# Will this change to a Trainium2 kernel pass its check?

The kernel runs 3 model parts in a row (loftr, citri, dsdec) on the 8 cores of one Trainium2 chip. It is written with Tile and Bass and kept as a source tree under src/, which a build step joins into one file. The check builds it, runs it in the instruction-level simulator with the race detector on, and compares the outputs with a reference. The source before the change passes.

## The change

~~~diff
--- a/src/loftr/load.py
+++ b/src/loftr/load.py
@@ -18,7 +18,7 @@
     consts.edges(k, sp, pid)
     consts.rows(sp, k.small.loftr, a.vr1b, [ins["loftr_" + v] for v in ("g_m", "b_m", "b_mup", "b_mdown")])
     sp.wait_ge(k.small.values, 32)
-    stream.run(k, WQ, weights(k, "w_q", "w_o"))
+    stream.run(k, WQ, weights(k, "w_q"))
     consts.rows(act, k.small.gains, a.vr1, [ins["loftr_g_a"], ins["loftr_b_a"]])
     act.preload_act_table_set("natural_log_exp_and_others")
     act.wait_ge(k.dve, 2)
--- a/src/loftr/plan.py
+++ b/src/loftr/plan.py
@@ -1,6 +1,6 @@
 WQ, WO, WMUP, WMDOWN = 0, 1, 2, 6
 STATE = (
-    "ident ones5 ones10 ones11 e0 eps edge x vr1 vr1b brow vc1 xh st1 mv1 rs1 hT neg ek kk vv qT sn sd wk wv wq wo vr2 vr2b "
+    "ident ones5 ones10 ones11 e0 eps edge x vr1 vr1b brow vc1 xh st1 mv1 rs1 hT neg ek kk vv qT sn sd wk wv wq vr2 vr2b "
 )
 DENSE = (
     "ident eps edge vr2 vr2b gl lat0 lat1 lat2 lat3 latT0 latT1 latT2 wuk wq3 sall sn sd qT neg mixT brow wo x1b ones5 mu1 c1 c1q rs2 h2 gb1 vc1 wmup hid1 wmdown y0c y0o "
--- a/src/schedule.py
+++ b/src/schedule.py
@@ -65,7 +65,7 @@
     with section(k, "dense", "4567", plan1.DENSE + plan2.DENSE, ("begun", 1, "h3 y0r"), ("norm3", 1, "wup", "0123")):
         k.nc.sync.wait_ge(k.dve, n.dve)
         n = mlp.bias(k, n)
-        stream.run(k, plan1.WMUP, [*(x for w in load.weights(k, "w_mup", "w_mdown") for x in stream.pieces(w)), *(load3.cache(k, b) for b in range(2))])
+        stream.run(k, plan1.WO, [*load.weights(k, "w_o"), *(x for w in load.weights(k, "w_mup", "w_mdown") for x in stream.pieces(w)), *(load3.cache(k, b) for b in range(2))])
         n = load2.taps(k, n)
         n = conv.diagonals(k, n, range(8))
         n = down.begin(k, n)
@@ -78,20 +78,19 @@
             return cache.turned(k, n, 1, late[1])
         n = mlp.norm(k, n, *between(k, 0, (3, 4, 0, 0)), more)
         n = mlp.up(k, n)
-        n = x = cache.copied(k, n, 1, late[1], late[0], alone=True)
+        n = cache.copied(k, n, 1, late[1], late[0], alone=True)
         vectors.vectors(k)
         n = vectors.turn(k, n)
         n = mlp.down(k, n)
-        k.nc.tensor.wait_ge(k.dve, x.dve)
-        n = norm2.bias(k, load2.columns(k, vectors.columns(k, n, 7), 0))
         stream.run(k, plan2.WUP, [*load2.up(k), *(load3.cache(k, b) for b in range(2, 4))])
         stream.run(k, plan2.WDOWN, load2.second(k, o.pe))
         stream.run(k, plan3.WUK, [load3.keys(k), *load3.queries(k)])
         down.bias(k)
         n, ready = conv.edges(k, n)
+        n = load2.columns(k, vectors.columns(k, n, 2), 3)
         n = conv.run(k, n, ready)
         c = n.pe
-        n = vectors.blank(k, n)
+        n = norm2.bias(k, vectors.blank(k, n))
         k.nc.gpsimd.nop().then_inc(k.mark.begun, 1)
         pe, one, two = [], ((4, 6, n.act + 5, 0),), []
         def fill(i, n):
~~~

## Review

The change moves the w_o load from the WQ stream to the dense section, drops wo from STATE, removes a tensor wait on the vector count and moves norm2.bias. This read asks how src/schedule.py orders these calls.

~~~text
$ cat -n src/schedule.py | sed -n '1,80p'
1	from src.citri import conv, down, gate, pair, up
2	from src.citri import load as load2
3	from src.citri import norm as norm2
4	from src.citri import out as out2
5	from src.citri import plan as plan2
6	from src.common import consts, rows, stream
7	from src.common.kernel import START
8	from src.common.sections import close, section, solo
9	from src.dsdec import cache, context, final, latent, scores, vectors, weights
10	from src.dsdec import down as down3
11	from src.dsdec import load as load3
12	from src.dsdec import mlp as mlp3
13	from src.dsdec import oproj as oproj3
14	from src.dsdec import plan as plan3
15	from src.dsdec import query as query3
16	from src.loftr import kv, load, mlp, norm, oproj, out, query, state
17	from src.loftr import plan as plan1
18	def first(k):
19	    with section(k, "state", "01234567", plan1.STATE, ("state", 4, "ssend")):
20	        load.start(k)
21	        n = consts.fixed(k, START)
22	        n = kv.counts(k, state.blank(k, n))
23	        k.nc.tensor.wait_ge(k.dve, 1)
24	        consts.warm(k, 3, 38)
25	        n = g = norm.gains(k, n)
26	        consts.warm(k, 3, 8)
27	        n = s = norm.stats(k, n, 0)
28	        n = r = norm.rows(k, n, 0, s.act)
29	        consts.warm(k, 3, 24)
30	        n, ready = norm.blocks(k, n, 0, r.pe, g.act)
31	        n = s = norm.stats(k, n, 1)
32	        n = p = kv.first(k, n, 0, ready)
33	        n = u = norm.rows(k, n, 1, s.act)
34	        n = m = kv.low(k, n, 0, p.pe)
35	        n, ready = norm.blocks(k, n, 1, u.pe, g.act)
36	        n = e = kv.power(k, n, 0, m.dve)
37	        k.nc.tensor.wait_ge(k.pool, 3)
38	        n = p = kv.second(k, n, 0, ready)
39	        n = m = kv.low(k, n, 1, p.pe)
40	        n = kv.keys(k, n, 0, e.act)
41	        n = p = kv.first(k, n, 1)
42	        n = e = kv.power(k, n, 1, m.dve)
43	        n = kv.values(k, n, 0, p.pe)
44	        n = p = kv.second(k, n, 1)
45	        f = n
46	        n = kv.keys(k, n, 1, e.act)
47	        n = kv.values(k, n, 1, p.pe)
48	        consts.warm(k, 5, 4)
49	        kv.state(k, f, 0, k.mark.state)
50	        n = kv.state(k, n, 1, k.mark.state)
51	        n = query.project(k, n)
52	        n = load.columns(k, n)
53	        n = oproj.begin(k, n)
54	        n = consts.means(k, n)
55	        close(k, n, "state")
56	    return n
57	def between(k, b, bank):
58	    before = []
59	    def wait(n):
60	        before.append(n.pe)
61	        return cache.turned(k, n, b, (bank,))
62	    return wait, lambda n: cache.copied(k, n, b, (bank,), before[0], alone=True)
63	def second(k, n):
64	    a = k.a
65	    with section(k, "dense", "4567", plan1.DENSE + plan2.DENSE, ("begun", 1, "h3 y0r"), ("norm3", 1, "wup", "0123")):
66	        k.nc.sync.wait_ge(k.dve, n.dve)
67	        n = mlp.bias(k, n)
68	        stream.run(k, plan1.WMUP, [*(x for w in load.weights(k, "w_mup", "w_mdown") for x in stream.pieces(w)), *(load3.cache(k, b) for b in range(2))])
69	        n = load2.taps(k, n)
70	        n = conv.diagonals(k, n, range(8))
71	        n = down.begin(k, n)
72	        n = state.total(k, n)
73	        n = query.mix(k, n)
74	        n = o = oproj.run(k, n)
75	        late = []
76	        def more(n):
77	            late.extend((n.pe, ((0, 7, n.act - 1, 0),)))
78	            return cache.turned(k, n, 1, late[1])
79	        n = mlp.norm(k, n, *between(k, 0, (3, 4, 0, 0)), more)
80	        n = mlp.up(k, n)
~~~

The lines show state and dense sections, with oproj.begin at line 53 inside state and the stream at line 68 in dense. This search asks where wo, WQ, WO and the column helpers are used across src/.

~~~text
$ grep -rnE '\bwo\b|\bWQ\b|\bWO\b|\bWMUP\b|w_o\b|k\.sums|WMDOWN|WUP\b|def (columns|bias|run|weights|begin|pieces|copied|turned|turn|vectors|blank|edges|section|close|solo)\(' src
src/citri/down.py:8:def begin(k, n):
src/citri/down.py:14:def bias(k):
src/citri/norm.py:4:def run(k, n, pe, fill):
src/citri/norm.py:25:def bias(k, n):
src/citri/plan.py:1:WUP, WDOWN, WSQ, WEX = 12, 16, 17, 23
src/citri/conv.py:12:def edges(k, n):
src/citri/conv.py:25:def run(k, n, ready):
src/citri/up.py:3:from src.citri.plan import WUP
src/citri/up.py:7:def run(k, n, own, dve=0, free=(), between=None):
src/citri/up.py:16:        ready = [[(k.dve, dve - 7 + i), stream.landed(k, WUP + b // 4)] if own and o == 0 else [] for i, b in enumerate(ORDER)]
src/citri/load.py:10:def vectors(k):
src/citri/load.py:16:def columns(k, n, bank):
src/citri/out.py:1:def turn(k, n, dve, mark):
src/main.py:6:    columns = {"dsdec_" + n: (None, CORES) for n in ("w_q", "w_kv", "w_o", "w_gate", "w_up", "w_down")}
src/schedule.py:68:        stream.run(k, plan1.WMUP, [*(x for w in load.weights(k, "w_mup", "w_mdown") for x in stream.pieces(w)), *(load3.cache(k, b) for b in range(2))])
src/schedule.py:87:        stream.run(k, plan2.WUP, [*load2.up(k), *(load3.cache(k, b) for b in range(2, 4))])
src/schedule.py:125:        n = vectors.gains(k, n, k.a.wq3, 0, 384, *(stream.landed(k, plan3.WQ + i) for i in range(stream.PIECES)))
src/schedule.py:199:def run(k):
src/common/arena.py:48:W1 = [("wk", [128, 4, 512], BF), ("wv", [128, 4, 512], BF), ("wq", [128, 4, 512], BF), ("wo", [128, 4, 512], BF)]
src/common/sections.py:2:def section(k, name, banks, names, *ready):
src/common/sections.py:5:def solo(k, mark, *tensors):
src/common/sections.py:7:def close(k, n, name):
src/common/stream.py:2:def run(k, first, loads):
src/common/stream.py:11:def pieces(load):
src/common/consts.py:26:def edges(k, engine, pid):
src/common/consts.py:43:def turn(k, n, rows, count, bank, out):
src/common/transposes.py:1:def turn(k, bank, pieces):
src/common/softmax.py:6:def bias(k, n, apart, stats, scale):
src/loftr/query.py:4:from src.loftr.plan import WQ
src/loftr/query.py:9:    stream.wait(nc.tensor, k, WQ)
src/loftr/kv.py:6:def weights(k, i):
src/loftr/mlp.py:4:from src.loftr.plan import WMDOWN, WMUP
src/loftr/mlp.py:25:def bias(k, n):
src/loftr/mlp.py:31:    stream.wait(nc.tensor, k, WMUP, stream.PIECES)
src/loftr/mlp.py:45:    stream.wait(nc.tensor, k, WMDOWN, stream.PIECES)
src/loftr/state.py:4:def blank(k, n):
src/loftr/plan.py:1:WQ, WO, WMUP, WMDOWN = 0, 1, 2, 6
src/loftr/plan.py:3:    "ident ones5 ones10 ones11 e0 eps edge x vr1 vr1b brow vc1 xh st1 mv1 rs1 hT neg ek kk vv qT sn sd wk wv wq wo vr2 vr2b "
src/loftr/plan.py:6:    "ident eps edge vr2 vr2b gl lat0 lat1 lat2 lat3 latT0 latT1 latT2 wuk wq3 sall sn sd qT neg mixT brow wo x1b ones5 mu1 c1 c1q rs2 h2 gb1 vc1 wmup hid1 wmdown y0c y0o "
src/loftr/load.py:4:from src.loftr.plan import WQ
(69 lines in all)
~~~

The listing, cut at 40 of 69 lines, showed wo placed in W1 of arena.py line 48 and in both plans, and the column helper in citri/load.py line 16. This read asks what surrounds the moved norm2.bias and load2.columns in the old order.

~~~text
$ cat -n src/schedule.py | sed -n '79,130p'
79	        n = mlp.norm(k, n, *between(k, 0, (3, 4, 0, 0)), more)
80	        n = mlp.up(k, n)
81	        n = x = cache.copied(k, n, 1, late[1], late[0], alone=True)
82	        vectors.vectors(k)
83	        n = vectors.turn(k, n)
84	        n = mlp.down(k, n)
85	        k.nc.tensor.wait_ge(k.dve, x.dve)
86	        n = norm2.bias(k, load2.columns(k, vectors.columns(k, n, 7), 0))
87	        stream.run(k, plan2.WUP, [*load2.up(k), *(load3.cache(k, b) for b in range(2, 4))])
88	        stream.run(k, plan2.WDOWN, load2.second(k, o.pe))
89	        stream.run(k, plan3.WUK, [load3.keys(k), *load3.queries(k)])
90	        down.bias(k)
91	        n, ready = conv.edges(k, n)
92	        n = conv.run(k, n, ready)
93	        c = n.pe
94	        n = vectors.blank(k, n)
95	        k.nc.gpsimd.nop().then_inc(k.mark.begun, 1)
96	        pe, one, two = [], ((4, 6, n.act + 5, 0),), []
97	        def fill(i, n):
98	            pe.append(n.pe)
99	            if i == 0:
100	                return out.copy(k, out.turn(k, n), n.pe + 2, (0,))
101	            if i == 1:
102	                return cache.turned(k, n, 2, one)
103	            if i == 2:
104	                n = cache.copied(k, n, 2, one, pe[1], alone=True)
105	                two.append((7, 4, 0, n.dve))
106	                return n
107	            k.nc.scalar.wait_ge(k.act, n.act)
108	            k.nc.scalar.nop().then_inc(k.mark.norm3, 1)
109	            k.nc.scalar.preload_act_table_set("gelu_apprx_tanh_and_others")
110	            return out.copy(k, cache.turned(k, n, 3, two), pe[0] + 2, (1, 2))
111	        n = norm2.run(k, n, c, fill)
112	        k.nc.vector.wait_ge(k.dve, n.dve)
113	        k.nc.vector.nop().then_inc(k.mark.h3, 1)
114	        k.nc.scalar.wait_ge(k.act, n.act)
115	        k.nc.scalar.nop().then_inc(k.mark.y0r, 1)
116	        close(k, n, "dense")
117	    k.tc.no_sync_barrier()
118	    return n, pe[3], two
119	def half(k, n, pe, two):
120	    with section(k, "pair", "01237", plan2.PAIR, ("gate", 3, "e2s psend", "45")):
121	        n = vectors.pad(k, n, k.a.wgate)
122	        dve = n.dve
123	        n = cache.copied(k, n, 3, two, pe)
124	        n = up.run(k, n, True, dve)
125	        n = vectors.gains(k, n, k.a.wq3, 0, 384, *(stream.landed(k, plan3.WQ + i) for i in range(stream.PIECES)))
126	        before = n.act
127	        stream.behind(k, 1)
128	        stream.run(k, plan2.WEX, [load2.excite(k)])
129	        load3.latent(k)
130	        n = up.run(k, n, False, free=[before - 3 + b for b in range(4)], between=down.rows(k, n, before))
~~~

The earlier read stopped at line 80 of schedule.py and the arena listing names wo at line 48. This read asks which offsets the arena gives wo, wmup and their neighbours.

~~~text
$ cat -n src/common/arena.py | sed -n '1,80p'
1	from src.common.ops import BF, F32
2	BASE, END = 16640, 229344
3	BANKS = 8
4	def lay(base, *items):
5	    out = {}
6	    for name, shape, dtype in items:
7	        size = 4 if dtype == F32 else 2
8	        for n in shape[1:]:
9	            size *= n
10	        out[name] = (base, shape, dtype)
11	        base += -(-size // 32) * 32
12	    return out, base
13	CONST = [
14	    ("ident", [128, 128], BF), ("ones5", [128, 128], BF), ("ones10", [128, 128], BF), ("ones11", [128, 128], BF),
15	    ("e0", [128, 184], BF), ("edge", [128, 4], F32), ("eps", [128, 4], F32), ("brow", [128, 4, 512], BF),
16	    ("vr1", [8, 128], BF), ("vr1b", [20, 128], BF), ("vc1", [128, 28], F32), ("vr2", [88, 128], BF), ("vr2b", [57, 128], BF), ("vc2", [128, 145], F32),
17	    ("vr3", [36, 128], BF), ("vc3", [128, 36], F32), ("turn", [64, 64], BF),
18	    ("whose", [96, 2, 6], BF), ("cs", [64, 2], F32), ("csb", [64, 2], BF),
19	]
20	ACT1 = [
21	    ("x", [128, 2, 512], BF), ("xh", [128, 2, 512], BF), ("st1", [128, 2, 6], F32), ("mv1", [128, 2, 2], F32), ("rs1", [128, 2], F32),
22	    ("hT", [128, 4, 192], BF), ("neg", [128, 2, 512], F32), ("ek", [128, 2, 512], BF), ("kk", [128, 2, 512], BF), ("vv", [128, 2, 4, 129], BF),
23	    ("ssend", [128, 4, 65], BF), ("sall", [128, 8, 260], BF), ("sn", [128, 4, 128], BF), ("sd", [128, 4, 128], BF),
24	    ("qT", [128, 4, 184], BF), ("mixT", [128, 4, 184], BF), ("x1b", [128, 4, 184], BF), ("c1", [128, 4, 184], BF), ("c1q", [128, 4, 184], BF),
25	    ("mu1", [128, 184], F32), ("rs2", [128, 184], F32), ("h2", [128, 4, 185], BF), ("gb1", [128, 8], F32), ("hid1", [128, 8, 184], BF),
26	]
27	KEEP = [("y0c", [128, 4, 184], BF), ("y0o", [128, 4, 128], BF), ("y0r", [128, 2, 512], BF)]
28	ACT2 = [
29	    ("ub", [128, 8, 128], BF), ("c2", [128, 8, 128], BF), ("c2q", [128, 8, 128], BF), ("mu2", [128, 128], F32), ("rs3", [128, 128], F32),
30	    ("h3", [128, 8, 129], BF), ("gb2", [128, 8], F32), ("h3p", [128, 8, 129], BF),
31	    ("hid2", [128, 8, 2, 132], BF), ("pat", [128, 14], BF), ("precv", [128, 8, 128], BF), ("yT", [128, 8, 128], BF), ("ysb", [128, 8], BF),
32	    ("e2s", [128, 121], BF), ("e2r", [128, 8, 121], BF), ("sq", [128, 4], F32), ("sqb", [128, 1], BF), ("gl", [128, 3, 8], F32),
33	    ("y1T", [128, 8, 128], BF), ("y1r", [128, 1024], BF),
34	]
35	ACT3 = [
36	    ("x3f", [128, 8, 48], F32), ("x3", [128, 8, 48], BF), ("x3q", [128, 8, 48], BF), ("r3", [128, 48], F32), ("r3c", [48, 1], F32),
37	    ("qn", [128, 2, 48], BF), ("qr", [64, 2, 48], BF), ("qs", [128, 8, 10, 6], BF), ("qall", [128, 8, 10, 6], BF), ("qpad", [128, 5, 6, 32], BF),
38	    ("kvs", [48, 72], BF), ("kvall", [6, 8, 72], BF), ("latn", [6, 512], BF), ("lsq", [128, 24], BF), ("newg", [128, 4, 6], F32), ("lrs", [128, 6], F32), ("krt", [64, 6], BF),
39	    ("newT", [128, 5, 6], BF), ("P", [96, 2, 512], BF), ("smx", [96, 2, 6], F32), ("sown", [96, 2, 3], F32), ("snew", [96, 2], F32), ("dg", [96, 2, 96], BF), ("PT", [128, 2, 4, 96], BF), ("pn", [96, 2, 6], BF), ("PTn", [6, 2, 96], BF), ("ctxT", [128, 4, 96], BF),
40	    ("y2T", [128, 16, 48], BF), *((f"y2r{q}", [48, 512], BF) for q in range(4)), ("rotT", [64, 6, 512], BF),
41	]
42	PSEND = [("psend", [128, 8, 128], BF)]
43	ACT3B = [
44	    ("mixs", [128, 16, 6], BF), ("mixall", [128, 8, 96], BF), ("os", [128, 2, 48], BF), ("oall", [128, 8, 96], BF),
45	    ("xn", [128, 16, 48], F32), ("xnq", [128, 16, 48], BF), ("xg2", [128, 16, 48], BF), ("r4", [128, 48], F32),
46	    ("gt", [128, 3, 48], F32), ("tt", [128, 3, 48], F32), ("ut", [128, 3, 48], F32), ("hid3", [128, 3, 48], BF), ("fs", [128, 96], BF),
47	]
48	W1 = [("wk", [128, 4, 512], BF), ("wv", [128, 4, 512], BF), ("wq", [128, 4, 512], BF), ("wo", [128, 4, 512], BF)]
49	W1B = [("wdown", [128, 8, 1024], BF)]
50	W1C = [("wupg", [128, 16, 384], BF)]
51	W2 = [("wmup", [128, 4, 1024], BF), ("wmdown", [128, 8, 512], BF)]
52	W2B = [("wgate", [128, 16, 384], BF), ("hidall", [128, 8, 144], BF), ("fall", [128, 8, 96], BF)]
53	W3 = [("wup", [128, 8, 1024], BF)]
54	W3B = [(f"wuv{b}", [128, 2048], BF) for b in range(4)]
55	W4 = [(f"latT{b}", [128, 4, 512], BF) for b in range(3)]
56	DIAG = [("diag", [128, 8, 11, 128], BF)]
57	DIAGB = [*((f"latT{b}", [128, 4, 512], BF) for b in range(3, 6)), ("wo3", [128, 16, 256], BF)]
58	LATE = [("wdown3", [128, 24, 256], BF)]
59	OWN = [("wq3", [128, 16, 384], BF), ("wsq", [128, 8, 128], BF), ("wex", [128, 1024], BF), *((f"lat{b}", [128, 4, 512], BF) for b in range(6)),
60	       ("rot", [128, 6, 4, 64], BF),
61	       ("wkv", [128, 16, 72], BF), ("wuk", [128, 4, 2, 128], BF), ("wukT", [128, 2, 512], BF)]
62	def plan():
63	    spots, marks = {}, {}
64	    def put(mark, base, items, room=None):
65	        got, end = lay(base, *items)
66	        assert room is None or end <= base + room, (mark, end - base, room)
67	        spots.update(got)
68	        marks[mark] = end
69	        return end
70	    a = put("const", BASE, CONST)
71	    b = max(put("act1", a, ACT1), put("act3", a, ACT3))
72	    c = put("keep", b, KEEP)
73	    d = put("act2", c, ACT2)
74	    put("psend", spots["c2"][0], PSEND, 2048)
75	    put("act3b", c, ACT3B, 12832)
76	    e = put("w1", d, W1)
77	    put("w1b", d, W1B, e - d)
78	    put("w1c", d, W1C, e - d)
79	    f = put("w2", e, W2)
80	    put("w2b", e, W2B, f - e)
~~~

The arena lines show wo as the fourth W1 item and wdown of W1B starting at the same base; schedule.py lines 85 to 94 show the removed wait and the moved helpers. This read asks which banks and columns conv.edges and conv.run use.

~~~text
$ cat -n src/citri/conv.py | sed -n '1,70p'
1	from src.citri.config import CONV_N, FIRST, ORDER, OWN_IN, OWN_OUT, TAPS
2	from src.common.ops import OP, spread
3	from src.common.gemm import product
4	BANKS = (0, 1, 7)
5	def diagonals(k, n, blocks):
6	    k.nc.gpsimd.wait_ge(k.act, n.act)
7	    for b in blocks:
8	        taps = k.a.vc2[:, 0:88].rearrange("p (j b) -> p j b", b=8)[:, :, b]
9	        k.nc.gpsimd.affine_select(out=k.a.diag[:, b], in_=spread(taps, 2, 128), compare_op=OP.is_equal, fill=0.0, base=0,
10	                                  pattern=[[0, TAPS], [-1, 128]], channel_multiplier=1).then_inc(k.pool, 1)
11	    return n._replace(pool=n.pool + len(blocks))
12	def edges(k, n):
13	    nc, a = k.nc, k.a
14	    early, late = (128, 6, 2), (122, 6, 3)
15	    for engine, sem, h, (first, m, e) in ((nc.gpsimd, k.pool, 0, early), (nc.gpsimd, k.pool, 0, late), (nc.vector, k.dve, 1, early), (nc.gpsimd, k.pool, 1, late)):
16	        cols = a.y0c[:, 2 * h:2 * h + 2, first:first + m]
17	        engine.wait_ge(*((k.act, n.act) if h else (k.dve, n.dve)))
18	        engine.tensor_scalar(cols, cols, a.edge[:, e:e + 1], None, OP.mult).then_inc(sem, 1)
19	    at = 0
20	    for first, m in OWN_IN:
21	        nc.gpsimd.tensor_copy(a.y0o[:, :, at:at + m], a.y0c[:, :, first:first + m]).then_inc(k.pool, 1)
22	        at += m
23	    ready = (((k.pool, n.pool + 2),), ((k.pool, n.pool + 3), (k.dve, n.dve + 1)))
24	    return n._replace(dve=n.dve + 1, pool=n.pool + 5), ready
25	def run(k, n, ready):
26	    nc, a = k.nc, k.a
27	    for s, b in enumerate(ORDER):
28	        for sem, value in ready[s // 4] if s % 4 == 0 else ():
29	            nc.tensor.wait_ge(sem, value)
30	        out = a.f32(BANKS[s // 3])[:, (s % 3) * CONV_N:(s % 3 + 1) * CONV_N]
31	        ins = product(k, out, ((a.diag[:, b, j, :], a.y0c[:, b % 4, FIRST + j:FIRST + j + CONV_N]) for j in range(TAPS)))
32	        if s in (2, 5, 7):
33	            ins.then_inc(k.pe, 1)
34	            n = n._replace(pe=n.pe + 1)
35	    return n
36	def parts(a, i):
37	    out, at, m = [], 0, (3, 3, 2)[i]
38	    bank = a.f32(BANKS[i])[:, 0:m * CONV_N].rearrange("p (b c) -> p b c", b=m)
39	    for first, n in OWN_OUT:
40	        out.append((bank[:, :, first:first + n], slice(3 * i, 3 * i + m), slice(at, at + n), m))
41	        at += n
42	    return out
~~~

The lines so far do not show the stream's count rules, nor what columns, bias and oproj wait for. This search asks for the waits and vector columns across src/citri.

~~~text
$ grep -rnE 'load.py:|vc2|vr[23]|def |stream\.|columns|gb2' src/citri
src/citri/down.py:8:def begin(k, n):
src/citri/down.py:14:def bias(k):
src/citri/down.py:16:def rows(k, n, act):
src/citri/down.py:19:    def piece(i):
src/citri/down.py:24:    def between(o):
src/citri/down.py:26:            stream.wait(nc.tensor, k, WDOWN)
src/citri/down.py:37:def partial(k, n, blocks, act):
src/citri/down.py:45:        bias = a.vc2[:, at:at + 1]
src/citri/down.py:53:def own(k, n, blocks):
src/citri/down.py:60:def scaled(k, n, pe):
src/citri/down.py:65:def received(k, n):
src/citri/down.py:71:def gated(k, n, act):
src/citri/norm.py:4:def run(k, n, pe, fill):
src/citri/norm.py:24:    return norms.scale(k, n, act, a.c2, a.rs3[:], a.h3, 128, a.vc2, [VEC["g_a"] + b for b in ORDER])
src/citri/norm.py:25:def bias(k, n):
src/citri/norm.py:27:    bias = k.a.vc2[:, VEC["b_a"]:VEC["b_a"] + 8].rearrange("p (h q) -> p q h", h=2)
src/citri/gate.py:8:def sums(k, n, mark):
src/citri/gate.py:18:def squeeze(k, n, mark):
src/citri/gate.py:20:    stream.wait(nc.tensor, k, WSQ)
src/citri/gate.py:27:def gather(k):
src/citri/gate.py:29:def excite(k, n, more):
src/citri/gate.py:33:    nc.scalar.activation(out=a.sqb[:], in_=a.sq[:, 0:1], func=AF.Relu, scale=1 / 1024, bias=a.vc2[:, VEC["b_sq"]:VEC["b_sq"] + 1]).then_inc(k.act, 1)
src/citri/gate.py:39:    stream.wait(nc.tensor, k, WEX)
src/citri/gate.py:45:    nc.vector.tensor_tensor(a.gl[:, 1, :], a.f32(4)[:, 0:8], a.vc2[:, VEC["b_ex"]:VEC["b_ex"] + 8], OP.add).then_inc(k.dve, 1)
src/citri/gate.py:52:def forward(k, n):
src/citri/plan.py:3:    "ones10 vc2 diag wdown wsq vr3 vc3 csb cs turn ub mu2 c2 c2q rs3 pat qs qpad whose "
src/citri/plan.py:6:    "brow pat y0o gb2 h3 h3p hid2 vc2 wup wdown wsq ysb wgate latT3 vc3 wq3 wkv wex "
src/citri/conv.py:5:def diagonals(k, n, blocks):
src/citri/conv.py:8:        taps = k.a.vc2[:, 0:88].rearrange("p (j b) -> p j b", b=8)[:, :, b]
src/citri/conv.py:12:def edges(k, n):
src/citri/conv.py:25:def run(k, n, ready):
src/citri/conv.py:36:def parts(a, i):
src/citri/up.py:7:def run(k, n, own, dve=0, free=(), between=None):
src/citri/up.py:16:        ready = [[(k.dve, dve - 7 + i), stream.landed(k, WUP + b // 4)] if own and o == 0 else [] for i, b in enumerate(ORDER)]
src/citri/up.py:21:            nc.vector.tensor_tensor(a.gb2[:, o:o + 1], out[:, 128:129], a.vc2[:, at:at + 1], OP.add).then_inc(k.dve, 1)
src/citri/up.py:25:            nc.scalar.activation(out=a.hid2[:, o, j, 0:128], in_=out[:, 0:128], func=AF.Gelu_apprx_tanh, bias=a.gb2[:, o:o + 1],
src/citri/load.py:2:def up(k):
src/citri/load.py:5:def second(k, o):
src/citri/load.py:8:def excite(k):
src/citri/load.py:10:def vectors(k):
(50 lines in all)
~~~

conv.py line 4 names banks 0, 1 and 7, which conv.run uses, with its waits from conv.edges line 23; the search did not show columns' waits. Does oproj, in particular begin inside the state section, read wo before the moved load, and which banks do loftr's products use?

~~~text
$ grep -rnE 'oproj\.py|a\.wo\b|\bWO\b|stream\.wait|wait_ge|f32\(|def (begin|run|up|down|mix|total|bias|norm)|BANKS|a\.bf\(' src/loftr
src/loftr/norm.py:7:    k.nc.tensor.wait_ge(k.small.gains, 32)
src/loftr/norm.py:8:    k.nc.tensor.wait_ge(k.pool, 2)
src/loftr/norm.py:12:    v.wait_ge((k.small.x0, k.small.x1)[t], (16, 48)[t])
src/loftr/norm.py:14:    v.wait_ge(k.dve, n.dve + 1)
src/loftr/norm.py:16:    act.wait_ge(k.dve, n.dve + 2)
src/loftr/norm.py:18:    act.wait_ge(k.act, n.act + 1)
src/loftr/norm.py:23:    nc.vector.wait_ge(k.act, act)
src/loftr/norm.py:25:    nc.tensor.wait_ge(k.dve, n.dve + 1)
src/loftr/norm.py:34:        engine.wait_ge(k.act, act)
src/loftr/norm.py:35:        engine.wait_ge(k.pe, pe)
src/loftr/norm.py:37:        src = a.bf(4 * t + b // 2)[:, b % 2 * 128:b % 2 * 128 + m]
src/loftr/query.py:9:    stream.wait(nc.tensor, k, WQ)
src/loftr/query.py:10:    nc.tensor.wait_ge(k.small.loftr, 96)
src/loftr/query.py:13:            out = a.f32(QUERIES[h])[:, (b % 2) * NP:(b % 2) * NP + NP]
src/loftr/query.py:17:        nc.vector.wait_ge(k.pe, n.pe + h + 1)
src/loftr/query.py:18:        nc.vector.tensor_scalar(a.neg[:, h, 0:2 * NP], a.f32(QUERIES[h])[:, 0:2 * NP], 0.0, None, OP.min).then_inc(k.dve, 1)
src/loftr/query.py:21:        nc.scalar.wait_ge(k.dve, n.dve + h + 1)
src/loftr/query.py:23:        nc.vector.wait_ge(k.act, n.act + h + 1)
src/loftr/query.py:25:        nc.vector.scalar_tensor_tensor(out, a.f32(QUERIES[h])[:, 0:2 * NP], 0.0, ek, OP.max, OP.add).then_inc(k.dve, 1)
src/loftr/query.py:27:def mix(k, n):
src/loftr/query.py:32:                nc.tensor.wait_ge(k.act, n.act - 1 + i)
src/loftr/query.py:33:                nc.tensor.wait_ge(k.dve, n.dve - 1 + i)
src/loftr/query.py:35:                ins = nc.tensor.matmul(a.f32(bank + h)[:, (g % 2) * NP:(g % 2) * NP + NP], w[:, g, :], a.qT[:, g, :], start=True, stop=True)
src/loftr/query.py:38:        nc.scalar.wait_ge(k.pe, n.pe + 2 * h + 1)
src/loftr/query.py:39:        nc.scalar.activation(out=den, in_=a.f32(3 + h)[:, 0:2 * NP], func=AF.Ln, scale=SMALL, bias=a.eps[:, 2:3]).then_inc(k.act, 1)
src/loftr/query.py:40:        nc.scalar.wait_ge(k.act, n.act + 2 * h + 1)
src/loftr/query.py:42:        nc.vector.wait_ge(k.pe, n.pe + 2 * h + 2)
src/loftr/query.py:43:        nc.vector.wait_ge(k.act, n.act + 2 * h + 2)
src/loftr/query.py:44:        nc.vector.tensor_tensor(a.mixT[:, 2 * h:2 * h + 2, :].rearrange("p b c -> p (b c)"), a.f32(1 + h)[:, 0:2 * NP], den, OP.mult).then_inc(k.dve, 1)
src/loftr/kv.py:11:    product(k, a.f32((KEYS, VALUES)[i][0]), pieces).then_inc(k.pe, 1)
src/loftr/kv.py:17:            out, cols = a.f32((KEYS, VALUES)[i][1])[SPLIT * h:SPLIT * h + SPLIT, 0:256], slice(256 * h, 256 * h + 256)
src/loftr/kv.py:24:    k.nc.gpsimd.wait_ge(k.small.edge, 16)
src/loftr/kv.py:29:    k.nc.vector.wait_ge(k.pe, pe)
src/loftr/kv.py:30:    k.nc.vector.tensor_scalar(k.a.neg[:, t, 0:WIDTH[t]], k.a.f32(KEYS[t])[:, 0:WIDTH[t]], 0.0, None, OP.min).then_inc(k.dve, 1)
src/loftr/kv.py:33:    k.nc.scalar.wait_ge(k.dve, dve)
src/loftr/kv.py:37:    k.nc.vector.wait_ge(k.act, act)
src/loftr/kv.py:39:    k.nc.vector.scalar_tensor_tensor(k.a.kk[:, t, w], k.a.f32(KEYS[t])[:, w], 0.0, k.a.ek[:, t, w], OP.max, OP.add).then_inc(k.dve, 1)
src/loftr/kv.py:43:    v = a.f32(VALUES[t])[:, 0:WIDTH[t]].rearrange("p (g c) -> p g c", g=groups)
src/loftr/kv.py:45:    engine.wait_ge(k.pe, pe)
src/loftr/kv.py:46:    engine.wait_ge(k.small.edge, 16)
(83 lines in all)
~~~

The banks remain open for dsdec, since schedule.py lines 79 to 86 interleave cache and vectors work. This read asks which banks cache.turned and cache.copied use and which engine empties them.

~~~text
$ cat -n src/dsdec/cache.py | sed -n '1,60p'
1	from src.common import stream
2	from src.dsdec.plan import LAT, ROT, WUK
3	from src.common import transposes
4	def turn_keys(k, n, bank):
5	    stream.wait(k.nc.tensor, k, WUK)
6	    transposes.turn(k, bank, ((k.a.wuk[:, c, h, :], h * 512 + c * 128) for h in range(2) for c in range(4))).then_inc(k.pe, 1)
7	    return n._replace(pe=n.pe + 1)
8	def copy_keys(k, n, bank, pe):
9	    k.nc.vector.wait_ge(k.pe, pe)
10	    k.nc.vector.tensor_copy(k.a.wukT[:].rearrange("p h c -> p (h c)"), k.a.bf(bank)).then_inc(k.dve, 1)
11	    return n._replace(dve=n.dve + 1)
12	def turned(k, n, first, banks):
13	    for i, (*pair, act, dve) in enumerate(banks):
14	        for h in range(2):
15	            k.nc.tensor.wait_ge(*((k.dve, dve) if h else (k.act, act)))
16	            if h == 0:
17	                stream.wait(k.nc.tensor, k, LAT[first + i])
18	            cols = [slice(128 * (2 * h + c), 128 * (2 * h + c) + 128) for c in range(2)]
19	            transposes.turn(k, pair[h], ((k.a.lat[first + i][:, j, cols[c]], c * 512 + j * 128) for c in range(2) for j in range(4))).then_inc(k.pe, 1)
20	    return n._replace(pe=n.pe + 2 * len(banks))
21	def copied(k, n, first, banks, pe, alone=False):
22	    nc = k.nc
23	    act, dve = (nc.scalar, nc.scalar.copy, k.act), (nc.vector, nc.vector.tensor_copy, k.dve)
24	    for i, (*pair, _, _) in enumerate(banks):
25	        for h, (engine, copy, sem) in enumerate((dve if alone else act, dve)):
26	            engine.wait_ge(k.pe, pe + 2 * i + h + 1)
27	            copy(k.a.latT[first + i][:, 2 * h:2 * h + 2, :].rearrange("p c s -> p (c s)"), k.a.bf(pair[h])).then_inc(sem, 1)
28	    m = len(banks)
29	    return n._replace(act=n.act + (0 if alone else m), dve=n.dve + (2 * m if alone else m))
30	def latents(k, n, first, banks):
31	    banks = [(x, y, n.act + left, n.dve + left) for x, y, left in banks]
32	    return copied(k, turned(k, n, first, banks), first, banks, n.pe)
33	def rotary(k, n, banks):
34	    nc, a = k.nc, k.a
35	    stream.wait(nc.tensor, k, ROT)
36	    for i in range(3):
37	        bank = a.bf(banks[i])
38	        transposes.turn(k, banks[i], ((a.rot[:, 2 * i + b, j, :], b * 512 + j * 128) for b in range(2) for j in range(4))).then_inc(k.pe, 1)
39	        engine, copy, sem = ((nc.scalar, nc.scalar.copy, k.act) if i == 1 else (nc.vector, nc.vector.tensor_copy, k.dve))
40	        engine.wait_ge(k.pe, n.pe + i + 1)
41	        copy(a.rotT[:, 2 * i:2 * i + 2, :].rearrange("p b s -> p (b s)"), bank[0:64, :]).then_inc(sem, 1)
42	    return n._replace(pe=n.pe + 3, act=n.act + 1, dve=n.dve + 2)
~~~

The loftr lines up to kv did not reach oproj; cache.py lines 23 to 27 show the vector engine empties both banks when alone is set. This read asks how mlp.norm, up and down leave banks 2 and 3, and who empties them.

~~~text
$ cat -n src/loftr/mlp.py | sed -n '1,70p'
1	from src.common import consts, norms, stream
2	from src.common.ops import AF, OP
3	from src.loftr.config import NP, VEC
4	from src.loftr.plan import WMDOWN, WMUP
5	from src.common.gemm import block, product
6	def norm(k, n, wait, filled, more):
7	    nc, a = k.nc, k.a
8	    half = [a.f32(5 + h)[:, 0:2 * NP].rearrange("p (b c) -> p b c", b=2) for h in range(2)]
9	    nc.vector.wait_ge(k.pe, n.pe - 1)
10	    nc.vector.tensor_copy(a.x1b[:, 0:2, :], half[0]).then_inc(k.dve, 1)
11	    nc.scalar.wait_ge(k.pe, n.pe)
12	    nc.scalar.copy(a.x1b[:, 2:4, :], half[1]).then_inc(k.act, 1)
13	    n = n._replace(act=n.act + 1, dve=n.dve + 1)
14	    consts.warm(k, 1, 6)
15	    nc.tensor.wait_ge(k.act, n.act)
16	    nc.tensor.wait_ge(k.dve, n.dve)
17	    n = norms.mean(k, n, a.ones5[:], 7, NP, [a.x1b[:, b, :] for b in range(4)], a.mu1[:])
18	    n = wait(n)
19	    n = norms.center(k, n, [(half[h], a.c1[:, 2 * h:2 * h + 2, :], a.mu1[:], 2) for h in range(2)],
20	                     [(a.c1[:, 2 * h:2 * h + 2, :], a.c1q[:, 2 * h:2 * h + 2, :], h + 1) for h in range(2)])
21	    n = filled(n)
22	    n = norms.deviation(k, n, a.ones5[:], 0, NP, [(a.c1q[:, b, :], n.act - 1 + b // 2) for b in range(4)], a.eps[:, 0:1], a.rs2[:])
23	    n = more(n)
24	    return norms.scale(k, n, n.act, a.c1, a.rs2[:], a.h2, NP, a.vc1, [VEC["g_m"] + b for b in range(4)])
25	def bias(k, n):
26	    k.nc.vector.wait_ge(k.act, n.act)
27	    k.nc.vector.tensor_copy(k.a.h2[:, :, NP:NP + 1], k.a.vc1[:, VEC["b_m"]:VEC["b_m"] + 4].unsqueeze(2)).then_inc(k.dve, 1)
28	    return n._replace(dve=n.dve + 1)
29	def up(k, n):
30	    nc, a = k.nc, k.a
31	    stream.wait(nc.tensor, k, WMUP, stream.PIECES)
32	    for o in range(8):
33	        out = a.f32(1 + o % 4)
34	        if o >= 4:
35	            nc.tensor.wait_ge(k.act, n.act + o - 3)
36	        product(k, out[:, 0:NP + 1], ((block(a.wmup, i, o), a.h2[:, i, :], *[(k.dve, n.dve - 3 + i)] * (o == 0)) for i in range(4))).then_inc(k.pe, 1)
37	        at = VEC["b_mup"] + o
38	        nc.vector.wait_ge(k.pe, n.pe + o + 1)
39	        nc.vector.tensor_tensor(a.gb1[:, o:o + 1], out[:, NP:NP + 1], a.vc1[:, at:at + 1], OP.add).then_inc(k.dve, 1)
40	        nc.scalar.wait_ge(k.dve, n.dve + o + 1)
41	        nc.scalar.activation(out=a.hid1[:, o, :], in_=out[:, 0:NP], func=AF.Gelu_apprx_tanh, bias=a.gb1[:, o:o + 1]).then_inc(k.act, 1)
42	    return n._replace(pe=n.pe + 8, act=n.act + 8, dve=n.dve + 8)
43	def down(k, n):
44	    nc, a = k.nc, k.a
45	    stream.wait(nc.tensor, k, WMDOWN, stream.PIECES)
46	    nc.scalar.preload_act_table_set("natural_log_exp_and_others")
47	    for o in range(4):
48	        at = (o % 2) * NP
49	        out = a.f32(5 + o // 2)[:, at:at + NP]
50	        ins = product(k, out, ((block(a.wmdown, i, o), a.hid1[:, i, :], *[(k.act, n.act - 7 + i)] * (o == 0)) for i in range(8)), start=False, shared=True)
51	        if o % 2:
52	            ins.then_inc(k.pe, 1)
53	    for o in range(4):
54	        src = a.f32(5 + o // 2)[:, (o % 2) * NP:(o % 2) * NP + NP]
55	        bias = a.vc1[:, VEC["b_mdown"] + o:VEC["b_mdown"] + o + 1]
56	        (nc.vector, nc.scalar)[o // 2].wait_ge(k.pe, n.pe + o // 2 + 1)
57	        if o < 2:
58	            nc.vector.tensor_scalar(a.y0c[:, o, :], src, bias, None, OP.add).then_inc(k.dve, 1)
59	        else:
60	            nc.scalar.activation(out=a.y0c[:, o, :], in_=src, func=AF.Identity, bias=bias).then_inc(k.act, 1)
61	    return n._replace(pe=n.pe + 2, act=n.act + 2, dve=n.dve + 2)
~~~

Alongside the banks of mlp, the columns themselves matter: vectors.turn, vectors.columns and vectors.blank stand at schedule.py lines 83, 86 and 94. This read asks what each waits for and which counts it raises.

~~~text
$ cat -n src/dsdec/vectors.py | sed -n '1,60p'
1	from src.common import consts
2	from src.common.ops import OP
3	def vectors(k):
4	    a, ins, sp = k.a, k.ins, k.nc.sync
5	    consts.rows(sp, k.small.dsdec, a.vr3, [ins["dsdec_" + v] for v in ("g_a", "g_m", "g_c")])
6	    for i, name in enumerate(("dsdec_cos", "dsdec_sin")):
7	        for h in range(2):
8	            sp.dma_start(out=a.csb[32 * h:32 * h + 32, i:i + 1], in_=ins[name].rearrange("o c -> c o")).then_inc(k.small.dsdec, 16)
9	def columns(k, n, bank):
10	    k.nc.tensor.wait_ge(k.small.dsdec, 112)
11	    return consts.turn(k, n, k.a.vr3, 36, bank, k.a.vc3[:])
12	def turn(k, n):
13	    nc, a = k.nc, k.a
14	    nc.gpsimd.memset(a.turn[:], 0.0).then_inc(k.pool, 1)
15	    for i, (base, fill) in enumerate(((-32, 1.0), (32, -1.0))):
16	        nc.gpsimd.wait_ge(k.pool, n.pool + i + 1)
17	        nc.gpsimd.affine_select(out=a.turn[:], in_=a.turn[:], compare_op=OP.not_equal, fill=fill, base=base, pattern=[[1, 64]],
18	                                channel_multiplier=-1).then_inc(k.pool, 1)
19	    nc.vector.wait_ge(k.small.dsdec, 112)
20	    nc.vector.tensor_copy(a.cs[:], a.csb[:]).then_inc(k.dve, 1)
21	    nc.vector.wait_ge(k.dve, n.dve + 1)
22	    nc.vector.wait_ge(k.pool, n.pool + 3)
23	    nc.vector.tensor_scalar(a.turn[:], a.turn[:], a.cs[:, 1:2], None, OP.mult).then_inc(k.dve, 1)
24	    nc.vector.wait_ge(k.dve, n.dve + 2)
25	    nc.vector.scalar_tensor_tensor(a.turn[:], a.ident[0:64, 0:64], a.cs[:, 0:1], a.turn[:], OP.mult, OP.add).then_inc(k.dve, 1)
26	    return n._replace(dve=n.dve + 3, pool=n.pool + 3)
27	def blank(k, n):
28	    a = k.a
29	    for t in (a.qs[:], a.qpad[:]):
30	        k.nc.gpsimd.memset(t, 0.0).then_inc(k.pool, 1)
31	    k.nc.vector.memset(a.whose[:], 0.0).then_inc(k.dve, 1)
32	    k.nc.vector.wait_ge(k.dve, n.dve + 1)
33	    for t in range(2):
34	        for i in range(3):
35	            k.nc.vector.memset(a.whose[32 * i:32 * i + 32, t, 3 * t + i:3 * t + i + 1], 1.0).then_inc(k.dve, 1)
36	    return n._replace(dve=n.dve + 7, pool=n.pool + 2)
37	def pad(k, n, w):
38	    k.nc.gpsimd.memset(w[:, :, 352:384], 0.0).then_inc(k.pool, 1)
39	    return n._replace(pool=n.pool + 1)
40	def gains(k, n, w, first, width, *ready):
41	    for sem, value in ready:
42	        k.nc.vector.wait_ge(sem, value)
43	    for i in range(16):
44	        k.nc.vector.tensor_scalar(w[:, i, 0:width], w[:, i, 0:width], k.a.vc3[:, first + i:first + i + 1], None, OP.mult).then_inc(k.dve, 1)
45	    return n._replace(dve=n.dve + 16)
~~~

mlp.up uses banks 1 to 4, and mlp.down line 50 makes the tensor engine wait for all eight activations, which precedes reuse of banks 2 and 3. This read asks what citri's norm run and bias wait for and count.

~~~text
$ cat -n src/citri/norm.py | sed -n '1,35p'
1	from src.citri import conv
2	from src.citri.config import ORDER, VEC
3	from src.common import consts, norms
4	def run(k, n, pe, fill):
5	    nc, a = k.nc, k.a
6	    for i, (engine, copy, sem) in enumerate(((nc.scalar, nc.scalar.copy, k.act), (nc.vector, nc.vector.tensor_copy, k.dve), (nc.scalar, nc.scalar.copy, k.act))):
7	        engine.wait_ge(k.pe, pe - 2 + i)
8	        for src, b, c, m in conv.parts(a, i):
9	            copy(a.ub[:, b, c], src).then_inc(sem, 1)
10	    n = u = n._replace(act=n.act + 4, dve=n.dve + 2)
11	    n = fill(0, n)
12	    nc.tensor.wait_ge(k.act, u.act)
13	    nc.tensor.wait_ge(k.dve, u.dve)
14	    n = norms.mean(k, n, a.ones10[:], 2, 128, [a.ub[:, b, :] for b in range(8)], a.mu2[:])
15	    n = fill(1, n)
16	    spans = (slice(0, 3), slice(3, 6), slice(6, 8))
17	    n = norms.center(k, n, [(src, a.c2[:, b, c], a.mu2[:, c], m) for i in range(3) for src, b, c, m in conv.parts(a, i)],
18	                     [(a.c2[:, s, :], a.c2q[:, s, :], 2 * i + 2) for i, s in enumerate(spans)])
19	    squares = n.act
20	    n = fill(2, n)
21	    n = norms.deviation(k, n, a.ones10[:], 3, 128, [(a.c2q[:, b, :], squares - 2 + b // 3) for b in range(8)], a.eps[:, 1:2], a.rs3[:])
22	    act = n.act
23	    n = fill(3, n)
24	    return norms.scale(k, n, act, a.c2, a.rs3[:], a.h3, 128, a.vc2, [VEC["g_a"] + b for b in ORDER])
25	def bias(k, n):
26	    k.nc.vector.wait_ge(k.act, n.act)
27	    bias = k.a.vc2[:, VEC["b_a"]:VEC["b_a"] + 8].rearrange("p (h q) -> p q h", h=2)
28	    k.nc.vector.tensor_copy(k.a.h3[:, :, 128].rearrange("p (q h) -> p q h", h=2), bias).then_inc(k.dve, 1)
29	    return n._replace(dve=n.dve + 1)
~~~

norm.py lines 12 to 21 put mean in bank 2 and deviation in bank 3 after waits on u.act and u.dve, and bias waits on n.act. Who reads wo and waits for WO, what does stream.landed count, and which engine reads the columns' bank?

~~~text
$ grep -rnE '\bWO[,)+ ]|a\.wo\b|def (wait|landed|begin|turn|behind|weights)\(|vr2b|landed\(k, (first|at|i|n)|k\.loads?\b|\(bank\)\[|return (\[|k\.)[a-z]|queue|tile_critical|enumerate\(loads|for .* in loads|tile_release|begun|len\(names|split\(\)' src
src/citri/down.py:8:def begin(k, n):
src/citri/load.py:9:    return k.a.wex[:], k.ins["citri_w_ex0"][:, :], ()
src/citri/load.py:11:    consts.rows(k.nc.sync, k.small.citri, k.a.vr2b, [k.ins["citri_" + v] for v in ("g_a0", "b_a0", "b_up0", "b_down0", "b_sq0", "b_ex0", "ls0")])
src/citri/load.py:18:    n = consts.turn(k, n, k.a.vr2b, 49, bank, k.a.vc2[:, 88:137])
src/citri/out.py:1:def turn(k, n, dve, mark):
src/schedule.py:59:    def wait(n):
src/schedule.py:65:    with section(k, "dense", "4567", plan1.DENSE + plan2.DENSE, ("begun", 1, "h3 y0r"), ("norm3", 1, "wup", "0123")):
src/schedule.py:95:        k.nc.gpsimd.nop().then_inc(k.mark.begun, 1)
src/common/arena.py:16:    ("vr1", [8, 128], BF), ("vr1b", [20, 128], BF), ("vc1", [128, 28], F32), ("vr2", [88, 128], BF), ("vr2b", [57, 128], BF), ("vc2", [128, 145], F32),
src/common/arena.py:100:        return [getattr(self, n)[:] for n in names.split()] + [self.bank[int(b)][:] for b in banks]
src/common/sections.py:4:    return k.tc.tile_critical(name=name, done=done)
src/common/sections.py:6:    return k.tc.tile_critical(name=mark, done={(getattr(k.mark, mark), 1): list(tensors)})
src/common/stream.py:4:    for i, (out, src, credits) in enumerate(loads, first):
src/common/stream.py:15:def landed(k, i):
src/common/stream.py:16:    return k.ring[i % RING], 16 * (i // RING + 1)
src/common/stream.py:17:def wait(engine, k, i, count=1):
src/common/stream.py:19:        engine.wait_ge(*landed(k, i + j))
src/common/stream.py:24:def behind(k, i):
src/common/rows.py:21:def landed(k, every, far, count, own, mark):
src/common/consts.py:25:        k.nc.tensor.matmul(k.a.f32(bank)[:, 0:128], k.a.ones5[:], k.a.ones5[:], start=True, stop=True)
src/common/consts.py:43:def turn(k, n, rows, count, bank, out):
src/common/consts.py:47:    nc.scalar.activation(out=out, in_=a.bf(bank)[:, 0:count], func=AF.Copy).then_inc(k.act, 1)
src/common/transposes.py:1:def turn(k, bank, pieces):
src/common/transposes.py:4:        ins = k.nc.tensor.transpose(k.a.bf(bank)[0:m, at:at + n], src, k.a.ident[0:n, 0:n])
src/common/norms.py:5:    out = k.a.f32(bank)[:, 0:width]
src/common/norms.py:21:    out = k.a.f32(bank)[:, 0:width]
src/common/kernel.py:10:MARKS = "begun keep0 keep1 norm3 state gate kvs qs mixs os hid3 pair y0 y0r y1r h3 parts rows1 y1 out0 out1 out2 out3"
src/common/kernel.py:15:            return SimpleNamespace(**{n: tc.alloc_semaphore(f"{kind}_{n}", **options) for n in names.split()})
src/loftr/kv.py:6:def weights(k, i):
src/loftr/plan.py:1:WQ, WO, WMUP, WMDOWN = 0, 1, 2, 6
src/loftr/plan.py:3:    "ident ones5 ones10 ones11 e0 eps edge x vr1 vr1b brow vc1 xh st1 mv1 rs1 hT neg ek kk vv qT sn sd wk wv wq wo vr2 vr2b "
src/loftr/plan.py:6:    "ident eps edge vr2 vr2b gl lat0 lat1 lat2 lat3 latT0 latT1 latT2 wuk wq3 sall sn sd qT neg mixT brow wo x1b ones5 mu1 c1 c1q rs2 h2 gb1 vc1 wmup hid1 wmdown y0c y0o "
src/loftr/load.py:5:def weights(k, *names):
src/loftr/load.py:6:    tiles = dict(w_k=k.a.wk, w_v=k.a.wv, w_q=k.a.wq, w_o=k.a.wo, w_mup=k.a.wmup, w_mdown=k.a.wmdown)
src/loftr/out.py:5:def turn(k, n):
src/loftr/out.py:15:        k.nc.scalar.copy(k.a.y0r[row:row + m, min(i, 1), :], k.a.bf(bank)[:m, at:at + 512]).then_inc(k.act, 1)
src/loftr/oproj.py:6:    return k.nc.tensor.matmul(k.a.f32(5 + b // 2)[:, at + cols.start:at + cols.stop], w, x, start=start, stop=stop, skip_group_check=True)
src/loftr/oproj.py:7:def begin(k, n):
src/loftr/oproj.py:18:    stream.wait(nc.tensor, k, WO)
src/loftr/oproj.py:23:                ins = add(k, b, a.wo[:, i, b * 128:b * 128 + 128], a.mixT[:, i, :], stop=i == 3)
(58 lines in all)
~~~

The lines show oproj.py line 18 as a WO wait, line 23 reading wo, stream.landed counting per k.ring[i % RING], and consts.turn's bank emptied by the scalar engine. Of lines 2 to 10 of stream.py the searches printed lines 2 and 4; RING's value was not read. Does the check pass?

## Verdict

1. The w_o load moves from the state section to the front of the dense stream, still as load 1. Line 16 of stream.py keys the count to that index, and oproj.py line 18 waits for WO before line 23. Ahead of this load, schedule.py line 66 makes the sync engine wait for state's vector count; no cycle was seen in the printed lines. That begin in oproj.py does not need wo is likely, not read. Ring reuse is open: RING's value and most of the body of stream.run were not read.
2. wdown starts at W1's base and covers wo. Its load still follows w_o and is given o.pe, the count after oproj.run; the body of second in citri/load.py was not read.
3. The deleted wait guarded banks 0 and 7, emptied by the vector engine (cache.py lines 23 to 27). conv.run now writes them, after pool counts whose operations wait for n.dve after mlp.down (conv.py lines 17 and 23), which includes the cache copies.
4. The columns now use banks 2 and 3. mlp.up used them, and mlp.py line 50 makes the tensor engine wait for all its activations. norm.py lines 12 to 21 wait for u.act, beyond the scalar reads of consts.py line 47, before mean and deviation reuse them.
5. norm2.bias waits for n.act before reading vc2. Columns precede conv.run, so c stays its last count; n.act still includes both columns.
6. The ring weighs most; indices are unchanged, so passing is likely.

Forecast: passes.

## The check

~~~text
tile_stack_loftr_citri_dsdec.py: 49 modules, 1731 lines
Relative error of output 0 in the simulator: 2.717e-03
Relative error of output 1 in the simulator: 4.004e-03
Relative error of output 2 in the simulator: 4.572e-03
1 passed
~~~

## What the pass rests on

The run passed with w_o in the dense stream, which does not show why. This read asks what oproj.begin and oproj.run do around the WO wait at line 18, and whether another wait would cover that load.

~~~text
$ cat -n src/loftr/oproj.py | sed -n '1,30p'
1	from src.common import stream
2	from src.loftr.config import NP, TILES
3	from src.loftr.plan import WO
4	def add(k, b, w, x, start=False, stop=False, cols=slice(0, NP)):
5	    at = (b % 2) * NP
6	    return k.nc.tensor.matmul(k.a.f32(5 + b // 2)[:, at + cols.start:at + cols.stop], w, x, start=start, stop=stop, skip_group_check=True)
7	def begin(k, n):
8	    a = k.a
9	    for b in range(4):
10	        c = slice(b * 128, b * 128 + 128)
11	        for t, (first, m) in enumerate(TILES):
12	            add(k, b, a.x[:m, t, c], a.ident[:m, :m], start=b % 2 == 0 and t == 0, cols=slice(first, first + m))
13	        ins = add(k, b, a.brow[:, 3, c], a.e0[:])
14	    ins.then_inc(k.pe, 1)
15	    return n._replace(pe=n.pe + 1)
16	def run(k, n):
17	    nc, a = k.nc, k.a
18	    stream.wait(nc.tensor, k, WO)
19	    for h in range(2):
20	        nc.tensor.wait_ge(k.dve, n.dve - 1 + h)
21	        for b in range(4):
22	            for i in (2 * h, 2 * h + 1):
23	                ins = add(k, b, a.wo[:, i, b * 128:b * 128 + 128], a.mixT[:, i, :], stop=i == 3)
24	            if h and b % 2:
25	                ins.then_inc(k.pe, 1)
26	    return n._replace(pe=n.pe + 2)
~~~

The open matter of the forecast was the ring of load semaphores. This read asks how stream.run orders a load that takes over the semaphore of an earlier one, and what behind does.

~~~text
$ cat -n src/common/stream.py | sed -n '1,30p'
1	from src.common.kernel import RING
2	def run(k, first, loads):
3	    sp = k.nc.sync
4	    for i, (out, src, credits) in enumerate(loads, first):
5	        if i >= RING:
6	            sp.wait_ge(k.ring[i % RING], 16 * (i // RING))
7	        for sem, value in credits:
8	            sp.wait_ge(sem, value)
9	        sp.dma_start(out=out, in_=src).then_inc(k.ring[i % RING], 16)
10	PIECES = 4
11	def pieces(load):
12	    out, src, credits = load
13	    m = out.shape[1] // PIECES
14	    return [(out[:, i * m:i * m + m], src[:, i * m:i * m + m], () if i else credits) for i in range(PIECES)]
15	def landed(k, i):
16	    return k.ring[i % RING], 16 * (i // RING + 1)
17	def wait(engine, k, i, count=1):
18	    for j in range(count):
19	        engine.wait_ge(*landed(k, i + j))
20	def release(k):
21	    k.tc.no_sync_barrier()
22	    k.nc.gpsimd.nop().then_inc(k.go, 1)
23	    k.tc.no_sync_barrier()
24	def behind(k, i):
25	    k.nc.sync.wait_ge(k.go, i)
~~~

stream.py line 6 makes the sync engine wait before a ring semaphore is reused; oproj.begin reads x, ident, brow and e0, not wo. Does oproj.run still have an order after the w_o load without line 18?

The wait for WO at line 18 of src/loftr/oproj.py makes the tensor engine wait until load 1, w_o, has landed in wo. The change issues that load late, from the dense section. The vector waits at line 20 cover mixT and likely say nothing of the load. Without line 18, the products at line 23 read wo while no semaphore orders them after the DMA, so the race detector should report a RaceCondition on wo between the sync engine's DMA and the tensor engine.

~~~diff
--- a/src/loftr/oproj.py
+++ b/src/loftr/oproj.py
@@ -15,7 +15,6 @@
     return n._replace(pe=n.pe + 1)
 def run(k, n):
     nc, a = k.nc, k.a
-    stream.wait(nc.tensor, k, WO)
     for h in range(2):
         nc.tensor.wait_ge(k.dve, n.dve - 1 + h)
         for b in range(4):
~~~

A data race: the check should fail in the simulator with a RaceCondition between the w_o DMA write of wo and the tensor engine's read in oproj.run, on one or more workers, before any output is compared.

~~~text
tile_stack_loftr_citri_dsdec.py: 49 modules, 1730 lines
E   concourse.bass_interp.WorkerRaceCondition: Worker process crashed during simulation: 1 (exit code 1), 2 (exit code 1), 3 (exit code 1), 4 (exit code 1), 5 (exit code 1), 6 (exit code 1), 7 (exit code 1), 8 (exit code 1)
E   Worker 1 raised bass_rust.RaceCondition: Single-core race (core 0)
E   READ(timed_kernel/wo_211) without proper synchronization with prior op WRITE(timed_kernel/wo_211) that updates ring1 to 16, but this READ only waited on ring1 >= 0. The prior op is SDMA packets on HWDGE queue of SP (qSPDynamicHW) engines 0,1,2,3,4,5,6,7,8,9,10,11,12,13,14,15 (#19 on engine 0).
E   Prior Instruction I-580 :  SP DMACopy wait:S[at_dve]>=30 out=[dt.bfloat16@timed_kernel/wo_211_set:[[2048, 128], [512, 4], [1, 512]]] in=[dt.bfloat16@loftr_w_o_set:[[512, 128], [65536, 4], [1, 512]]] queue=qSPDynamicHW mode=Copy oob_is_err=True cce_op=AluOpType.bypass single_packet=False ant_dge_precooked=True  update:S[ring1]+=16 layer=timed_kernel
E   Current Instruction I-653 :  PE Matmult wait:S[at_dve]>=34 out=[dt.float32@bank5_set:[[512, 128], [1, 184]]] in=[dt.bfloat16@timed_kernel/mixT_129_set:[[736, 128], [1, 184]], dt.bfloat16@timed_kernel/wo_211_set:[[2048, 128], [1, 128]]] start_tensor_calc=False stop_tensor_calc=False tile_size=(128, 128) tile_position=(0, 0)  layer=timed_kernel
E   Prior WRITE AP: PhysicalAccessPattern(ap=[[2048, 128], [512, 4], [1, 512]], offset=0, dtype=dt.bfloat16, dynamic_ap_info=None, memref='timed_kernel/wo_211', memsetref='timed_kernel/wo_211_set', shape_register=None, bass_ap=None)
E   Current READ AP: PhysicalAccessPattern(ap=[[2048, 128], [1, 128]], offset=0, dtype=dt.bfloat16, dynamic_ap_info=None, memref='timed_kernel/wo_211', memsetref='timed_kernel/wo_211_set', shape_register=None, bass_ap=None)
E   Shadow view of prior WRITE:258
E   Shadow view of current READ:340
E   Prior Instruction Traceback:
E     File "test_sim_stack_loftr_citri_dsdec.py", line 1161, in test_tile_stack_loftr_citri_dsdec
E       _rtest()
E     File "test_sim_stack_loftr_citri_dsdec.py", line 867, in test_tile_stack_loftr_citri_dsdec
E       _ret = tile_stack_loftr_citri_dsdec_kernel(tc, ins, outs)
E     File "src/main.py:9, in tile_stack_loftr_citri_dsdec_kernel
E       schedule__run(common_kernel__Kernel(tc, ins, outs))
E     File "src/schedule.py:202, in schedule__run
E       n, *two = schedule__second(k, n)
E     File "src/schedule.py:68, in schedule__second
E       common_stream__run(k, loftr_plan__WO, [*loftr_load__weights(k, "w_o"), *(x for w in loftr_load__weights(k, "w_mup", "w_mdown") for x in common_stream__pieces(w)), *(dsdec_load__cache(k, b) for b in range(2))])
E     File "src/common/stream.py:9, in common_stream__run
E       sp.dma_start(out=out, in_=src).then_inc(k.ring[i % common_kernel__RING], 16)
E   Current Instruction Traceback:
E     File "test_sim_stack_loftr_citri_dsdec.py", line 1161, in test_tile_stack_loftr_citri_dsdec
E       _rtest()
E     File "test_sim_stack_loftr_citri_dsdec.py", line 867, in test_tile_stack_loftr_citri_dsdec
E       _ret = tile_stack_loftr_citri_dsdec_kernel(tc, ins, outs)
E     File "src/main.py:9, in tile_stack_loftr_citri_dsdec_kernel
E       schedule__run(common_kernel__Kernel(tc, ins, outs))
E     File "src/schedule.py:202, in schedule__run
E       n, *two = schedule__second(k, n)
E     File "src/schedule.py:74, in schedule__second
E       n = o = loftr_oproj__run(k, n)
E     File "src/loftr/oproj.py:22, in loftr_oproj__run
E       ins = loftr_oproj__add(k, b, a.wo[:, i, b * 128:b * 128 + 128], a.mixT[:, i, :], stop=i == 3)
E     File "src/loftr/oproj.py:6, in loftr_oproj__add
E       return k.nc.tensor.matmul(k.a.f32(5 + b // 2)[:, at + cols.start:at + cols.stop], w, x, start=start, stop=stop, skip_group_check=True)
E   caused by RuntimeError: in instruction I-653: OpDebugInfo(OpDebugInfoData { op_name: None, tensorizer_id: None, filename: Some("tile_stack_loftr_citri_dsdec.py"), lineno: Some(1357), bass_funcname: Some("loftr_oproj__add"), kernel_name: Some("test_tile_stack_loftr_citri_dsdec:timed_kernel"), 
E   (The other workers' errors are in this exception's `raised`, and on stderr.)
1 failed
~~~

## Why

The change issues the w_o load from the dense section, still as load 1, so its DMA on the sync engine's queue raises ring1 to 16. In src/loftr/oproj.py, which the change leaves alone, line 18 makes the tensor engine wait for that count before line 23 reads wo. With the wait the check passed; with only line 18 removed, it ended in a RaceCondition between the w_o DMA and the matmul in oproj.run, although that matmul still waited for the vector count. The runs do not isolate the rest of the change: wo dropped from STATE, the columns' move to banks 2 and 3, the later norm2.bias and the deleted tensor wait.

In these runs, the read of wo held with a wait on its own load's ring count and failed when that wait was removed and the vector-count waits stayed.

Read before the verdict: src/schedule.py:1-80, src/schedule.py:79-130, src/common/arena.py:1-80, src/citri/conv.py:1-70, src/dsdec/cache.py:1-60, src/loftr/mlp.py:1-70, src/dsdec/vectors.py:1-60, src/citri/norm.py:1-35.
